# Will this change to a Trainium2 kernel pass its check?

The kernel runs 4 model parts in a row (eva02, gmlpl, whispd, pythia410) on the 8 cores of one Trainium2 chip. It is written with Tile and Bass and kept as a source tree under src/, which a build step joins into one file. The check builds it, runs it in the instruction-level simulator with the race detector on, and compares the outputs with a reference. The source before the change passes.

## The change

~~~diff
--- a/src/eva02/front.py
+++ b/src/eva02/front.py
@@ -27,6 +27,7 @@
 class Tables:
     def __init__(self, env, s, p, k):
         self.env, self.s, self.p, self.k = env, s, p, k
+        self.rows_turned = p.cols.turn_pe(env, k.ident, s)
     def expand(self):
         nc, p, s = self.env.nc, self.p, self.s
         self.expanded = []
@@ -37,22 +38,21 @@
                 t = s.pool(nc.gpsimd.tensor_copy(dst, src))
             self.expanded.append(t)
         s.keep(t, p.cs)
-    def turn(self):
+    def turn(self, ready):
         nc, p, s = self.env.nc, self.p, self.s
-        ps, free = self.env.arena.bank16(6, c.TOKENS), None
         for i in range(2):
-            wait(nc.tensor, self.expanded[i], free)
+            ps = self.env.arena.bank16(6 + i, c.TOKENS)
+            wait(nc.tensor, self.expanded[i], ready[6 + i])
             for j in range(c.SLOTS):
                 tr = nc.tensor.transpose(ps[:, j * 128:(j + 1) * 128], p.csx[:, i, j, :], self.k.ident[:])
             u = s.pe(tr)
-            wait(nc.scalar, u)
+            wait(nc.vector, u)
             table = (p.cos, p.sin)[i]
-            free = s.act(nc.scalar.copy(table[:, :c.TOKENS].rearrange("p (t s) -> p s t", s=c.SLOTS), ps.rearrange("p (s t) -> p s t", s=c.SLOTS)))
-            wait(nc.gpsimd, free)
+            t = s.dve(nc.vector.tensor_copy(table[:, :c.TOKENS].rearrange("p (t s) -> p s t", s=c.SLOTS), ps.rearrange("p (s t) -> p s t", s=c.SLOTS)))
+            wait(nc.gpsimd, t)
             self.done = s.pool(nc.gpsimd.tensor_copy(table[:, c.TOKENS:], table[:, :128]))
+        self.copied = t
         s.keep(u, p.csx)
-        wait(nc.tensor, free)
-        self.rows_turned = p.cols.turn_pe(self.env, self.k.ident, s)
     def columns(self):
         nc, p, s = self.env.nc, self.p, self.s
         s.keep(s.dve(nc.vector.tensor_copy(p.ga[:], p.ga16[:])), p.ga16)
--- a/src/eva02/steps.py
+++ b/src/eva02/steps.py
@@ -8,11 +8,13 @@
     pairs, a = env.arena.pairs, env.arena
     w, wb = p.w["a"], p.w["b"]
     with Section(env, "eva_front") as s:
+        warm(env, s, k, 10)
         tabs = front.Tables(env, s, p, k)
-        warm(env, s, k, 10)
-        normed = front.norm(env, s, p, {0: tabs.expand, 1: tabs.turn, 4: tabs.columns})
+        normed = front.norm(env, s, p, {4: tabs.columns})
+        tabs.expand()
         ready = front.turn(env, s, p, k, normed, tabs)
         raw, qraw = front.keys_queries(env, s, p, w, ready)
+        tabs.turn(ready)
         kr = front.Rotation(env, s, p, p.raw[:], p.kk[:], slice(0, c.TOKENS), a.pair(2, front.HALF), p.turnsin[0][:])
         qa = front.Rotation(env, s, p, w.raw[:], w.q[:], slice(0, 256), a.bank(3, 256), p.turnsin[1][:, :256])
         qb = front.Rotation(env, s, p, wb.raw[:], wb.q[:], slice(256, 640), a.bank(1, 384), p.turnsin[0][:, :384])
@@ -25,7 +27,7 @@
         kr.sine()
         qa.add()
         kr.add()
-        vdone = front.values(env, s, p, None, ready)
+        vdone = front.values(env, s, p, tabs.copied, ready)
         qb.swap(qbraw)
         qb.cosine(qbraw, tabs.done)
         qb.sine(kr.done)
~~~

## Review

The change moves the table transposes to after the key and query projections and swaps the Scalar engine for the Vector engine. What does front.py hold for norm, Tables and the start of turn before the change?

~~~text
$ cat -n src/eva02/front.py | sed -n '1,80p'
1	from concourse.mybir import AluOpType as Alu
2	from concourse.mybir import ActivationFunctionType as Act
3	from src.common.norm import row_apply, row_stats
4	from src.common.section import wait
5	from src.common.warm import warm
6	from src.eva02 import config as c
7	ON_ACT = (1, 3, 5)
8	HALF = c.TOKENS // 2
9	def norm(env, s, p, beside):
10	    nc, out = env.nc, []
11	    for i in range(c.SLOTS):
12	        buf = p.ln1[i]
13	        t = row_stats(env, s, buf, p.x[i][:], c.EPS)
14	        if i < c.SLOTS - 1:
15	            wait(nc.vector, buf.aggregated)
16	            u = s.dve(nc.vector.tensor_scalar(out=buf.mv[:, 0:1], in0=buf.mv[:, 0:1], scalar1=-1.0, scalar2=None, op0=Alu.mult))
17	            wait(nc.gpsimd, t, u)
18	            t = s.pool(nc.gpsimd.tensor_tensor(out=buf.mv[:, 0:1], in0=buf.mv[:, 0:1], in1=buf.mv[:, 1:2], op=Alu.mult))
19	            wait(nc.scalar, t)
20	            out.append(s.act(nc.scalar.activation(out=p.xn[i][:], in_=p.x[i][:], func=Act.Identity, scale=buf.mv[:, 1:2], bias=buf.mv[:, 0:1])))
21	            s.keep(out[-1], buf.mv)
22	        else:
23	            out.append(row_apply(env, s, buf, p.xn[i][:], p.x[i][:], t))
24	        if i in beside:
25	            beside[i]()
26	    return out
27	class Tables:
28	    def __init__(self, env, s, p, k):
29	        self.env, self.s, self.p, self.k = env, s, p, k
30	    def expand(self):
31	        nc, p, s = self.env.nc, self.p, self.s
32	        self.expanded = []
33	        for i in range(2):
34	            for two in range(2):
35	                dst = p.csx[:, i].rearrange("p s (h e two) -> p s h e two", h=c.HEADS, two=2)[:, :, :, :, two]
36	                src = p.cs[:, i].unsqueeze(2).to_broadcast([128, c.SLOTS, c.HEADS, 32])
37	                t = s.pool(nc.gpsimd.tensor_copy(dst, src))
38	            self.expanded.append(t)
39	        s.keep(t, p.cs)
40	    def turn(self):
41	        nc, p, s = self.env.nc, self.p, self.s
42	        ps, free = self.env.arena.bank16(6, c.TOKENS), None
43	        for i in range(2):
44	            wait(nc.tensor, self.expanded[i], free)
45	            for j in range(c.SLOTS):
46	                tr = nc.tensor.transpose(ps[:, j * 128:(j + 1) * 128], p.csx[:, i, j, :], self.k.ident[:])
47	            u = s.pe(tr)
48	            wait(nc.scalar, u)
49	            table = (p.cos, p.sin)[i]
50	            free = s.act(nc.scalar.copy(table[:, :c.TOKENS].rearrange("p (t s) -> p s t", s=c.SLOTS), ps.rearrange("p (s t) -> p s t", s=c.SLOTS)))
51	            wait(nc.gpsimd, free)
52	            self.done = s.pool(nc.gpsimd.tensor_copy(table[:, c.TOKENS:], table[:, :128]))
53	        s.keep(u, p.csx)
54	        wait(nc.tensor, free)
55	        self.rows_turned = p.cols.turn_pe(self.env, self.k.ident, s)
56	    def columns(self):
57	        nc, p, s = self.env.nc, self.p, self.s
58	        s.keep(s.dve(nc.vector.tensor_copy(p.ga[:], p.ga16[:])), p.ga16)
59	        ct = p.cols.turn_dve(self.env, s, self.rows_turned)
60	        wait(nc.vector, ct)
61	        self.bq8 = s.dve(nc.vector.tensor_scalar(out=p.bq8[:], in0=p.cols("b_q"), scalar1=0.125, scalar2=None, op0=Alu.mult))
62	        pairs = p.rot[:].rearrange("p (e two) -> p e two", two=2)
63	        ident = self.k.ident[:].rearrange("p (e two) -> p e two", two=2)
64	        nc.vector.tensor_scalar_mul(pairs[:, :, 0], ident[:, :, 1], -1.0)
65	        self.free = s.dve(nc.vector.tensor_copy(pairs[:, :, 1], ident[:, :, 0]))
66	def turn(env, s, p, k, normed, tables):
67	    nc, a = env.nc, env.arena
68	    turned = [None] * c.KT
69	    def block(kt, i):
70	        tr = nc.tensor.transpose(a.bank16(kt, c.TOKENS)[:, i * 128:(i + 1) * 128], p.xn[i][:, kt::c.KT], k.ident[:])
71	        if i == c.SLOTS - 1:
72	            turned[kt] = s.pe(tr)
73	    for i in range(c.SLOTS):
74	        wait(nc.tensor, normed[i])
75	        for kt in range(6):
76	            block(kt, i)
77	        if i < c.SLOTS - 1:
78	            warm(env, s, k, 3)
79	    wait(nc.tensor, tables.free)
80	    for kt in (6, 7):
~~~

These lines show the old Tables.turn using bank16(6) with a wait on its own reader, and the turned rows read by columns. The block turn uses bank16(kt). What do the rest of turn, keys_queries, values and Rotation read, write and wait on?

~~~text
$ cat -n src/eva02/front.py | sed -n '79,158p'
79	    wait(nc.tensor, tables.free)
80	    for kt in (6, 7):
81	        for i in range(c.SLOTS):
82	            block(kt, i)
83	    ready = []
84	    for kt in range(c.KT):
85	        ps, g, b = a.bank16(kt, c.TOKENS), p.ga[:, 0, kt:kt + 1], p.ga[:, 1, kt:kt + 1]
86	        if kt in ON_ACT:
87	            wait(nc.scalar, turned[kt], tables.free)
88	            ready.append(s.act(nc.scalar.activation(out=p.ht[:, kt, :], in_=ps, func=Act.Identity, scale=g, bias=b)))
89	        else:
90	            wait(nc.vector, turned[kt])
91	            ready.append(s.dve(nc.vector.tensor_scalar(out=p.ht[:, kt, :], in0=ps, scalar1=g, scalar2=b, op0=Alu.mult, op1=Alu.add)))
92	    s.keep(turned[-1], *p.x, *p.xn)
93	    s.keep(ready, p.ga)
94	    return ready
95	def keys_queries(env, s, p, w, ready):
96	    nc, a = env.nc, env.arena
97	    ps, pq = a.pair(0, HALF), a.bank(2, w.n * 128)
98	    t0 = w.slots[0] * 128
99	    for kt in range(c.KT):
100	        wait(nc.tensor, ready[:3], ready[kt])
101	        for h in range(2):
102	            mm = nc.tensor.matmul(ps[:, h, :], lhsT=p.wk[:, kt, :], rhs=p.ht[:, kt, h * HALF:(h + 1) * HALF], start=kt == 0, stop=kt == c.KT - 1)
103	        if kt == c.KT - 1:
104	            t = s.pe(mm)
105	        mm = nc.tensor.matmul(pq, lhsT=p.wq[:, kt, :], rhs=p.ht[:, kt, t0:t0 + w.n * 128], start=kt == 0, stop=kt == c.KT - 1)
106	    wait(nc.scalar, t)
107	    raw = s.act(nc.scalar.activation(out=p.raw[:].rearrange("p (h n) -> p h n", h=2), in_=ps, func=Act.Identity, bias=p.cols("b_k")))
108	    wait(nc.vector, s.pe(mm))
109	    qraw = s.dve(nc.vector.tensor_scalar(out=w.raw[:], in0=pq, scalar1=p.cols("b_q"), scalar2=0.125, op0=Alu.add, op1=Alu.mult))
110	    return raw, qraw
111	class Rotation:
112	    def __init__(self, env, s, p, src, dst, cols, ps, tmp):
113	        self.env, self.s, self.p, self.src, self.dst, self.cols, self.ps, self.tmp = env, s, p, src, dst, cols, ps, tmp
114	        self.two, self.table = len(ps.shape) == 3, slice(cols.start + 128, cols.stop + 128)
115	    def view(self, t):
116	        return t.rearrange("p (h n) -> p h n", h=2) if self.two else t
117	    def swap(self, raw, free=None):
118	        nc = self.env.nc
119	        wait(nc.tensor, raw, free)
120	        if self.two:
121	            for h in range(2):
122	                mm = nc.tensor.matmul(self.ps[:, h, :], lhsT=self.p.rot[:], rhs=self.src[:, h * HALF:(h + 1) * HALF], start=True, stop=True)
123	        else:
124	            mm = nc.tensor.matmul(self.ps, lhsT=self.p.rot[:], rhs=self.src, start=True, stop=True)
125	        self.swapped = self.s.pe(mm)
126	    def cosine(self, raw, tables, on_pool=False):
127	        nc = self.env.nc
128	        engine, mark = (nc.gpsimd, self.s.pool) if on_pool else (nc.vector, self.s.dve)
129	        wait(engine, raw, tables)
130	        self.first = mark(engine.tensor_tensor(out=self.dst, in0=self.src, in1=self.p.cos[:, self.table], op=Alu.mult))
131	    def sine(self, before=None):
132	        nc = self.env.nc
133	        wait(nc.vector, self.swapped, before)
134	        self.read = self.s.dve(nc.vector.tensor_tensor(out=self.view(self.tmp), in0=self.ps, in1=self.view(self.p.sin[:, self.table]), op=Alu.mult))
135	    def add(self):
136	        wait(self.env.nc.vector, self.first, self.read)
137	        self.done = self.s.dve(self.env.nc.vector.tensor_tensor(out=self.dst, in0=self.dst, in1=self.tmp, op=Alu.add))
138	        return self.done
139	def queries(env, s, p, w, bank, free, ready):
140	    nc = env.nc
141	    t0, n = w.slots[0] * 128, w.n * 128
142	    ps = env.arena.bank(bank, n)
143	    wait(nc.tensor, free, ready)
144	    for kt in range(c.KT):
145	        mm = nc.tensor.matmul(ps, lhsT=p.wq[:, kt, :], rhs=p.ht[:, kt, t0:t0 + n], start=kt == 0, stop=kt == c.KT - 1)
146	    wait(nc.scalar, s.pe(mm))
147	    return s.act(nc.scalar.activation(out=w.raw[:], in_=ps, func=Act.Identity, scale=0.125, bias=p.bq8[:]))
148	def values(env, s, p, free, ready):
149	    nc, a = env.nc, env.arena
150	    wait(nc.tensor, free, ready)
151	    for i in range(c.SLOTS):
152	        ps = a.bank(6 + i // 4, 512)[:, (i % 4) * 128:(i % 4 + 1) * 128]
153	        for kt in range(c.KT):
154	            mm = nc.tensor.matmul(ps, lhsT=p.ht[:, kt, i * 128:(i + 1) * 128], rhs=p.wv[:, kt, :], start=kt == 0, stop=kt == c.KT - 1)
155	        if i == 3:
156	            t = s.pe(mm)
157	    wait(nc.scalar, t)
158	    a1 = s.act(nc.scalar.copy(p.v[:, 0:4, :].rearrange("p i e -> p (i e)"), a.bank(6)))
~~~

The lines of front.py up to 80 show the transposes and their banks. The order in which Rotation, values and the other stages are issued sits in the step file named in the change. What order and which waits does steps.py give for the front section?

~~~text
$ cat -n src/eva02/steps.py | sed -n '1,70p'
1	from src.common import shared_stats
2	from src.common.rows import turn_slots
3	from src.common.section import Section, wait
4	from src.common.warm import warm
5	from src.eva02 import config as c
6	from src.eva02 import ffn, front, own
7	def project(env, k, p):
8	    pairs, a = env.arena.pairs, env.arena
9	    w, wb = p.w["a"], p.w["b"]
10	    with Section(env, "eva_front") as s:
11	        tabs = front.Tables(env, s, p, k)
12	        warm(env, s, k, 10)
13	        normed = front.norm(env, s, p, {0: tabs.expand, 1: tabs.turn, 4: tabs.columns})
14	        ready = front.turn(env, s, p, k, normed, tabs)
15	        raw, qraw = front.keys_queries(env, s, p, w, ready)
16	        kr = front.Rotation(env, s, p, p.raw[:], p.kk[:], slice(0, c.TOKENS), a.pair(2, front.HALF), p.turnsin[0][:])
17	        qa = front.Rotation(env, s, p, w.raw[:], w.q[:], slice(0, 256), a.bank(3, 256), p.turnsin[1][:, :256])
18	        qb = front.Rotation(env, s, p, wb.raw[:], wb.q[:], slice(256, 640), a.bank(1, 384), p.turnsin[0][:, :384])
19	        qa.swap(qraw, ready)
20	        kr.swap(raw, ready)
21	        qbraw = front.queries(env, s, p, wb, 0, raw, None)
22	        kr.cosine(raw, None, on_pool=True)
23	        qa.cosine(qraw, tabs.done)
24	        qa.sine()
25	        kr.sine()
26	        qa.add()
27	        kr.add()
28	        vdone = front.values(env, s, p, None, ready)
29	        qb.swap(qbraw)
30	        qb.cosine(qbraw, tabs.done)
31	        qb.sine(kr.done)
32	        qb.add()
33	        s.keep(kr.done, p.raw, p.kk)
34	        s.keep(qa.done, w.raw, w.q)
35	        s.keep(qb.done, wb.raw, wb.q)
36	        s.keep(s.now("pe"), p.ht, p.wk, p.wq, p.wv, p.rot, k.ident)
37	        s.keep(vdone, p.v, pairs[3], pairs[4])
38	        s.keep([qb.read, qbraw], pairs[0])
39	        s.keep([qa.read, qraw], pairs[1])
40	        s.keep(kr.read, pairs[2])
41	        s.keep(qb.done, *p.turnsin, p.cos, p.sin, p.cols.cols)
42	        s.keep(vdone, p.cols.cols, p.bq8)
43	def columns(env, k, *sets):
44	    with Section(env, "columns") as s:
45	        free = None
46	        for cols in sets:
47	            wait(env.nc.tensor, free)
48	            free = cols.turn(env, k.ident, s)
49	            s.keep(free, cols.cols, env.arena.pairs[3])
50	def attend(env, pipe, rounds=None):
51	    with Section(env, "eva_attend") as s:
52	        pipe.use(s)
53	        pipe.run(rounds) if rounds else pipe.finish()
54	def own_rows(env, k, p, wave, pair, idle=0):
55	    with Section(env, f"eva_own_{wave}") as s:
56	        env.fill.idle(s, idle)
57	        own.after_attention(env, s, p, k, p.w[wave], pair if isinstance(pair, int) else pair.take()[0])
58	def gate(env, k, p, wave, slots=None, idle=0):
59	    w, pairs = p.w[wave], env.arena.pairs
60	    slots = range(w.n) if slots is None else slots
61	    with Section(env, f"eva_gate_{wave}") as s:
62	        env.fill.idle(s, idle)
63	        ready = None
64	        if 0 in slots:
65	            ready = turn_slots(env, s, k, w.rows, w.ht, (4, 5, 6), p.cols2, "g_m", "b_m", (1, 3, 5))
66	            s.keep(ready[-3:], pairs[2], pairs[3])
67	            s.keep(ready, p.cols2.cols)
68	        used = {}
69	        for i in slots:
70	            used[i] = ffn.gate_slot(env, s, p, k, w, i, i % 2, ready if i == slots[0] else None, used.get(i - 2, [None])[0])
~~~

The step file shows rotations on bank 3, pair 2 and bank 1, queries on bank 0, and releases at lines 33 to 42; front.py line 152 puts values on banks 6 and 7. Hazards: banks 6 and 7, the unwaited turn_pe, later csx and cs release, table readers, semaphore counts. Where are these tiles allocated and read?

~~~text
$ grep -rnE 'csx|\bcs\b|turn_pe|turn_dve|turnsin|\.cos\b|\.sin\b|def (bank|bank16|pair)\b' src
src/common/arena.py:40:    def bank(self, i, n=512, rows=128):
src/common/arena.py:42:    def bank16(self, i, n=1024, rows=128):
src/common/arena.py:44:    def pair(self, i, n=512, rows=128):
src/common/columns.py:21:    def turn_pe(self, env, ident, s):
src/common/columns.py:25:    def turn_dve(self, env, s, turned):
src/common/columns.py:31:        return self.turn_dve(env, s, self.turn_pe(env, ident, s))
src/pythia410/plan.py:25:        self.cs = t("p_cs", [c.B, 2, c.ROT])
src/pythia410/cache.py:25:    nc.gpsimd.tensor_scalar(out=p.tab[:, :, 0:2, :], in0=p.cs[:].unsqueeze(2).to_broadcast(both), scalar1=0.125, scalar2=None, op0=Alu.mult)
src/pythia410/cache.py:26:    nc.gpsimd.tensor_copy(p.tab[:, :, 2:4, :], p.cs[:].unsqueeze(2).to_broadcast(both))
src/pythia410/load.py:13:    small = p.cols.loads() + [(p.cs, p.cs[:, i, :], env.ins["pythia410_" + n][0].partition_broadcast(c.B)) for i, n in enumerate(("cos", "sin"))]
src/eva02/front.py:35:                dst = p.csx[:, i].rearrange("p s (h e two) -> p s h e two", h=c.HEADS, two=2)[:, :, :, :, two]
src/eva02/front.py:36:                src = p.cs[:, i].unsqueeze(2).to_broadcast([128, c.SLOTS, c.HEADS, 32])
src/eva02/front.py:39:        s.keep(t, p.cs)
src/eva02/front.py:46:                tr = nc.tensor.transpose(ps[:, j * 128:(j + 1) * 128], p.csx[:, i, j, :], self.k.ident[:])
src/eva02/front.py:49:            table = (p.cos, p.sin)[i]
src/eva02/front.py:53:        s.keep(u, p.csx)
src/eva02/front.py:55:        self.rows_turned = p.cols.turn_pe(self.env, self.k.ident, s)
src/eva02/front.py:59:        ct = p.cols.turn_dve(self.env, s, self.rows_turned)
src/eva02/front.py:130:        self.first = mark(engine.tensor_tensor(out=self.dst, in0=self.src, in1=self.p.cos[:, self.table], op=Alu.mult))
src/eva02/front.py:134:        self.read = self.s.dve(nc.vector.tensor_tensor(out=self.view(self.tmp), in0=self.ps, in1=self.view(self.p.sin[:, self.table]), op=Alu.mult))
src/eva02/plan.py:13:        self.cs = t("e_cs", [128, 2, c.SLOTS, 32])
src/eva02/plan.py:14:        self.csx = t("e_csx", [128, 2, c.SLOTS, 128])
src/eva02/plan.py:19:        self.turnsin = [t("e_turnsin0", [128, c.TOKENS])]
src/eva02/plan.py:31:        self.cos = t("e_cos", [128, c.TOKENS + 128])
src/eva02/plan.py:32:        self.sin = t("e_sin", [128, c.TOKENS + 128])
src/eva02/plan.py:34:        self.turnsin.append(t("e_turnsin1", [128, 384]))
src/eva02/steps.py:16:        kr = front.Rotation(env, s, p, p.raw[:], p.kk[:], slice(0, c.TOKENS), a.pair(2, front.HALF), p.turnsin[0][:])
src/eva02/steps.py:17:        qa = front.Rotation(env, s, p, w.raw[:], w.q[:], slice(0, 256), a.bank(3, 256), p.turnsin[1][:, :256])
src/eva02/steps.py:18:        qb = front.Rotation(env, s, p, wb.raw[:], wb.q[:], slice(256, 640), a.bank(1, 384), p.turnsin[0][:, :384])
src/eva02/steps.py:41:        s.keep(qb.done, *p.turnsin, p.cos, p.sin, p.cols.cols)
src/eva02/load.py:8:    tables = [(p.cs, p.cs[:, i], s("eva02_" + n).rearrange("(p s) e -> p s e", p=128)) for i, n in enumerate(("cos", "sin"))]
~~~

The imports of front.py at line 4 name src.common.section for wait. How does Section count increments per engine, how does keep hold a tile, and what happens at the start and end of a section?

~~~text
$ cat -n src/common/section.py | sed -n '1,80p'
1	from collections import namedtuple
2	Tick = namedtuple("Tick", "line n")
3	class Line:
4	    def __init__(self, tc, name, step=1):
5	        self.sem, self.step, self.n = tc.alloc_semaphore(name), step, 0
6	    def mark(self, inst):
7	        inst.then_inc(self.sem, self.step)
8	        self.n += self.step
9	        return Tick(self, self.n)
10	    @property
11	    def now(self):
12	        return Tick(self, self.n)
13	def flat(ticks):
14	    for t in ticks:
15	        if isinstance(t, (list, tuple)) and not isinstance(t, Tick):
16	            yield from flat(t)
17	        elif t is not None:
18	            yield t
19	def wait(engine, *ticks):
20	    top = {}
21	    for t in flat(ticks):
22	        if t.n > top.get(t.line, 0):
23	            top[t.line] = t.n
24	    for line, n in top.items():
25	        engine.wait_ge(line.sem, n)
26	class Section:
27	    def __init__(self, env, name):
28	        self.env, self.name, self.done = env, name, {}
29	        self.lines, self.kept, self.bank7 = env.lines, {}, None
30	    def __enter__(self):
31	        for line in self.lines.values():
32	            line.n = 0
33	        self.guard = self.env.tc.tile_critical(name=self.name, done=self.done)
34	        self.guard.__enter__()
35	        return self
36	    def __exit__(self, *error):
37	        if error[0] is None:
38	            for (_, line), (tensor, n) in self.kept.items():
39	                self.done.setdefault((line.sem, n), []).append(tensor[:])
40	            for line in self.lines.values():
41	                if line.n:
42	                    self.done.setdefault((line.sem, line.n), [])
43	        return self.guard.__exit__(*error)
44	    def pe(self, inst):
45	        return self.lines["pe"].mark(inst)
46	    def act(self, inst):
47	        return self.lines["act"].mark(inst)
48	    def dve(self, inst):
49	        return self.lines["dve"].mark(inst)
50	    def pool(self, inst):
51	        return self.lines["pool"].mark(inst)
52	    def now(self, name):
53	        return self.lines[name].now
54	    def keep(self, ticks, *tensors):
55	        for tick in flat([ticks]):
56	            for tensor in tensors:
57	                key = tensor.name, tick.line
58	                if tick.n > self.kept.get(key, (None, 0))[1]:
59	                    self.kept[key] = tensor, tick.n
~~~

Section resets its per-engine counts at entry and hands the kept ticks of each tensor to tile_critical at exit. The eva02 plan places e_cs, e_csx, e_cos and e_sin at lines 13 to 32. In which order and from which zone does the plan take them?

~~~text
$ cat -n src/eva02/plan.py | sed -n '1,66p'
1	from src.common.arena import BF16, F32
2	from src.common.columns import Columns
3	from src.common.norm import NormBuffers, STATS
4	from src.eva02 import config as c
5	class Plan:
6	    def __init__(self, env, k):
7	        a, s = env.arena, env.src
8	        t = a["front"].take
9	        self.x = [t(f"e_x{i}", [128, c.D]) for i in range(c.SLOTS)]
10	        self.xn = [t(f"e_xn{i}", [128, c.D]) for i in range(c.SLOTS)]
11	        self.ht = t("e_ht", [128, c.KT, c.TOKENS])
12	        self.wk, self.wq, self.wv = (t(f"e_w{n}", [128, c.KT, c.COLS]) for n in "kqv")
13	        self.cs = t("e_cs", [128, 2, c.SLOTS, 32])
14	        self.csx = t("e_csx", [128, 2, c.SLOTS, 128])
15	        self.ga16 = t("e_ga16", [128, 2, c.KT])
16	        self.ga = t("e_ga", [128, 2, c.KT], F32)
17	        self.raw = t("e_rawk", [128, c.TOKENS])
18	        self.ln1 = [NormBuffers(a["front"], f"e_ln1_{i}", 128, c.D, k.power) for i in range(c.SLOTS)]
19	        self.turnsin = [t("e_turnsin0", [128, c.TOKENS])]
20	        a["front"].rewind()
21	        self.wgu = t("e_wgu", [128, c.KT, 2, c.FF])
22	        self.wdown = t("e_wdown", [c.FFW, c.FFK, c.D])
23	        t = a["main"].take
24	        self.brow = [None, t("e_brow1", [1, c.D])]
25	        self.bgu = t("e_bgu", [1, 2, c.FF])
26	        self.silu = [t(f"e_silu{i}", [128, c.FF]) for i in range(2)]
27	        vec = [(n, s("eva02_" + n), 128) for n in ("g_m", "b_m")] + [(n, s("eva02_" + n), c.FFW) for n in ("g_hid", "b_hid")]
28	        self.cols2 = Columns(env, a["main"], "e2", 6, vec)
29	        env.main_free = a["main"].at
30	        self.brow[0] = t("e_brow0", [1, c.D])
31	        self.cos = t("e_cos", [128, c.TOKENS + 128])
32	        self.sin = t("e_sin", [128, c.TOKENS + 128])
33	        self.rot = t("e_rot", [128, 128])
34	        self.turnsin.append(t("e_turnsin1", [128, 384]))
35	        self.bq8 = t("e_bq8", [128, 1], F32)
36	        self.kk = t("e_kk", [128, c.TOKENS])
37	        self.v = t("e_v", [128, c.SLOTS, c.COLS])
38	        self.neg = [t(f"e_neg{i}", [128, 1], F32) for i in range(2)]
39	        self.sum = [t(f"e_sum{i}", [128, 1], F32) for i in range(2)]
40	        self.p = [t(f"e_p{i}", [128, c.TOKENS]) for i in range(2)]
41	        self.pt = [t(f"e_pt{i}", [128, c.TOKENS]) for i in range(2)]
42	        self.wo = t("e_wo", [128, c.D])
43	        self.w = {w: Wave(env, a["wave_" + w], k, w) for w in c.WAVES}
44	        self.cols = Columns(env, a["main"], "e", 6, [(n, s("eva02_" + n), 128) for n in ("b_q", "b_k", "b_v")])
45	class Wave:
46	    def __init__(self, env, zone, k, w):
47	        t, n, own = zone.take, len(c.WAVES[w]), c.own_rows(w)
48	        self.name, self.slots, self.own, self.n = w, c.WAVES[w], own, n
49	        self.land = t(f"e_land_{w}", [128, n, c.D])
50	        self.rows = t(f"e_rows_{w}", [128, n, c.D])
51	        self.ht = t(f"e_ht2_{w}", [128, c.KT, n * 128])
52	        self.part = t(f"e_part_{w}", [128, n, c.D])
53	        self.raw = t(f"e_raw_{w}", [128, n * 128])
54	        self.q = t(f"e_q_{w}", [128, n * 128])
55	        self.mixt = t(f"e_mixt_{w}", [128, n * 128])
56	        self.xo = t(f"e_xo_{w}", [own, c.D])
57	        self.x1 = t(f"e_x1_{w}", [own, c.D], F32)
58	        self.xn = t(f"e_xn2_{w}", [own, c.D])
59	        self.ln = NormBuffers(zone, f"e_ln2_{w}", own, c.D, k.power)
60	        self.hid = t(f"e_hid_{w}", [128, n, c.FF])
61	        self.hst = t(f"e_hst_{w}", [128, n, STATS], F32)
62	        self.st_rows = t(f"e_str_{w}", [n * STATS, 128], F32)
63	        self.st_all = t(f"e_sta_{w}", [n * STATS, 8, 128], F32)
64	        self.mv = t(f"e_mv_{w}", [128, n, 2], F32)
65	        self.hidt = t(f"e_hidt_{w}", [c.FFW, c.FFK, n * 128])
66	        self.out = env.arena["link"].take(f"e_out_{w}", [own, c.D])
~~~

The methods bank, bank16 and pair are in arena.py, where the earlier list placed them at lines 40 to 44. Which pair holds each bank?

~~~text
$ cat -n src/common/arena.py | sed -n '1,45p'
1	from concourse import mybir
2	BF16, F32, U8 = mybir.dt.bfloat16, mybir.dt.float32, mybir.dt.uint8
3	WIDTH = {BF16: 2, F32: 4, U8: 1}
4	BASE = 16512
5	TOP = 229312
6	HOME = (0, 0, 1, 1, 2, 2, 3, 4)
7	class Zone:
8	    def __init__(self, nc, name, start, end):
9	        self.nc, self.name, self.start, self.end, self.at, self.high = nc, name, start, end, start, start
10	    def take(self, name, shape, dtype=BF16):
11	        size = WIDTH[dtype]
12	        for n in shape[1:]:
13	            size *= n
14	        size = (size + 31) // 32 * 32
15	        assert self.at + size <= self.end, f"zone {self.name}: {name} needs {size} bytes, {self.end - self.at} left"
16	        tensor = self.nc.alloc_sbuf_tensor_at(name, list(shape), dtype, offset=self.at)
17	        self.at += size
18	        self.high = max(self.high, self.at)
19	        return tensor
20	    def rewind(self, to=None):
21	        self.at = self.start if to is None else to
22	class Arena:
23	    def __init__(self, nc, zones):
24	        self.nc = nc
25	        assert nc.sbuf_base <= BASE
26	        self.slab = nc.alloc_sbuf_tensor("arena", [128, TOP - nc.sbuf_base], U8)
27	        at, self.zones = BASE, {}
28	        for name, size in zones:
29	            self.zones[name] = Zone(nc, name, at, at + size)
30	            at += size
31	        assert at <= TOP, f"zones reach {at - TOP} bytes past the end"
32	        self.pairs = [nc.alloc_psum_tensor(f"banks{i}", [128, 1 + (i < 3), 512], F32) for i in range(5)]
33	    def __getitem__(self, name):
34	        return self.zones[name]
35	    def span(self, name, first, last):
36	        self.zones[name] = Zone(self.nc, name, self.zones[first].start, self.zones[last].end)
37	        return self.zones[name]
38	    def homes(self, banks):
39	        return [self.pairs[i] for i in sorted({HOME[b] for b in banks})]
40	    def bank(self, i, n=512, rows=128):
41	        return self.pairs[HOME[i]][:rows, i % 2 if i < 6 else 0, :n]
42	    def bank16(self, i, n=1024, rows=128):
43	        return self.pairs[HOME[i]][:].bitcast(BF16)[:rows, i % 2 if i < 6 else 0, :n]
44	    def pair(self, i, n=512, rows=128):
45	        return self.pairs[i][:rows, :, :n]
~~~

turn_pe is now called in the constructor of Tables, ahead of anything else from it, and the list showed it at line 21 of columns.py. Which bank does turn_pe write, what does it read and which waits does it carry?

~~~text
$ cat -n src/common/columns.py | sed -n '1,36p'
1	from src.common.arena import BF16, F32
2	from src.common.section import wait
3	class Columns:
4	    def __init__(self, env, zone, prefix, bank, vectors):
5	        self.first, n, self.widths = {}, 0, {}
6	        for name, ap, width in vectors:
7	            self.first[name], self.widths[name] = n, width
8	            n += ap.shape[0] // width
9	        assert n <= 128
10	        self.rows = zone.take(f"{prefix}_rows", [n, 128], BF16)
11	        self.cols = zone.take(f"{prefix}_cols", [128, n], F32)
12	        self.n, self.bank, self.vectors = n, bank, vectors
13	    def clear(self, env):
14	        env.nc.vector.memset(self.rows[:], 0.0)
15	    def loads(self):
16	        out = []
17	        for name, ap, width in self.vectors:
18	            k, at = ap.shape[0] // width, self.first[name]
19	            out.append((self.rows, self.rows[at:at + k, :width], ap.rearrange("(k w) -> k w", w=width)))
20	        return out
21	    def turn_pe(self, env, ident, s):
22	        t = s.pe(env.nc.tensor.transpose(env.arena.bank16(self.bank, self.n), self.rows[:], ident[:self.n, :self.n]))
23	        s.keep(t, ident, self.rows)
24	        return t
25	    def turn_dve(self, env, s, turned):
26	        wait(env.nc.vector, turned)
27	        t = s.dve(env.nc.vector.tensor_copy(self.cols[:], env.arena.bank16(self.bank, self.n)))
28	        s.keep(t, self.cols)
29	        return t
30	    def turn(self, env, ident, s):
31	        return self.turn_dve(env, s, self.turn_pe(env, ident, s))
32	    def block(self, name, n):
33	        return self.cols[:, self.first[name]:self.first[name] + n]
34	    def __call__(self, name, j=0, rows=None):
35	        at = self.first[name] + j
36	        return self.cols[:rows or self.widths[name], at:at + 1]
~~~

norm in front.py calls row_stats and row_apply, and the change removes Pool and Tensor work between its slots. Which engines and ticks do row_stats and row_apply use?

~~~text
$ cat -n src/common/norm.py | sed -n '1,50p'
1	from concourse.mybir import AluOpType as Alu
2	from src.common.arena import F32
3	from src.common.section import wait
4	STATS = 6
5	def chunks(n, most=512):
6	    parts = -(-n // most)
7	    while n % parts:
8	        parts += 1
9	    return parts, n // parts
10	class NormBuffers:
11	    def __init__(self, zone, name, rows, n, power):
12	        self.power = power
13	        parts, _ = chunks(n)
14	        self.rows = rows
15	        self.st = zone.take(f"{name}_st", [rows, parts, STATS], F32)
16	        self.mv = zone.take(f"{name}_mv", [rows, 2], F32)
17	def power(env, s, x, eps, power, ready):
18	    nc = env.nc
19	    wait(nc.gpsimd, ready)
20	    wait(nc.gpsimd, s.pool(nc.gpsimd.tensor_scalar(out=x, in0=x, scalar1=eps, scalar2=None, op0=Alu.add)))
21	    return s.pool(nc.gpsimd.tensor_tensor(out=x, in0=x, in1=power, op=Alu.pow))
22	def row_stats(env, s, buf, src, eps, ready=None):
23	    nc = env.nc
24	    if not isinstance(src, list):
25	        parts, width = chunks(src.shape[-1])
26	        src = [(src[:, i * width:(i + 1) * width], ready) for i in range(parts)]
27	    buf.read = []
28	    for i, (piece, tick) in enumerate(src):
29	        wait(nc.vector, tick)
30	        t = s.dve(nc.vector.bn_stats(out=buf.st[:, i, :], in_=piece))
31	        buf.read.append(t)
32	    wait(nc.vector, t)
33	    t = buf.aggregated = s.dve(nc.vector.bn_aggr(out=buf.mv[:], in_=buf.st[:]))
34	    t = power(env, s, buf.mv[:, 1:2], eps, buf.power[:buf.rows, :], t)
35	    s.keep(t, buf.st, buf.power)
36	    return t
37	def row_apply(env, s, buf, out, src, ready, free=None):
38	    nc = env.nc
39	    wait(nc.vector, ready, free)
40	    t = s.dve(nc.vector.tensor_scalar(out=out, in0=src, scalar1=buf.mv[:, 0:1], scalar2=buf.mv[:, 1:2], op0=Alu.subtract, op1=Alu.mult))
41	    s.keep(t, buf.mv)
42	    return t
43	def row_norm(env, s, bufs, jobs, eps):
44	    stats, out = [], []
45	    for i, (src, _, ready) in enumerate(jobs):
46	        stats.append(row_stats(env, s, bufs[i], src, eps, ready))
47	        if i:
48	            out.append(row_apply(env, s, bufs[i - 1], jobs[i - 1][1], jobs[i - 1][0], stats[i - 1]))
49	    out.append(row_apply(env, s, bufs[len(jobs) - 1], jobs[-1][1], jobs[-1][0], stats[-1]))
50	    return out
~~~

HOME puts bank 6 in pairs[3] and bank 7 in pairs[4]. A new hazard: kr.cosine on Pool with tables None reads the cos tail that Pool itself wrote shortly before, while power at norm.py line 20 waits on its own Pool tick. Do the docs call same-engine accesses ordered?

~~~text
$ grep -rnE 'same engine|same-engine|in.order|pipelin|race detect|race_detect' docs
(library or docs, not printed)
~~~

The docs search pointed to 04-gpsimd-engine.md line 145, about unwaited pairs on Pool. Does the page order a Pool read behind the Pool write before it?

~~~text
$ cat -n docs/trainium-docs/engines/04-gpsimd-engine.md | sed -n '120,150p'
(library or docs, not printed)
~~~

The Pool page warns that an unwaited Pool pair is reported, in a case of different cores. The source has Pool waiting on its own tick at norm.py line 20 and front.py line 17, while kr.cosine passes None. The docs search also pointed to 01-bass.md line 203 on same-engine waits. What does that page require of one engine's own results?

~~~text
$ cat -n docs/trainium-docs/programming-models/01-bass.md | sed -n '170,222p'
(library or docs, not printed)
~~~

Line 203 of 01-bass.md says that waits within one engine are often needed; the Pool page asks for one where an instruction reads partitions that a different core wrote in the Pool instruction just before it. The detector's exact rule stays open. Does the check report the unwaited cos tail on Pool?

## Verdict

1. The change moves expand behind norm and Tables.turn behind keys_queries, gives each table its bank, and copies on Vector.
2. Banks 6 and 7: HOME puts them in pairs[3] and pairs[4]. The transposes wait for ready[6] and ready[7]; values waits for tabs.copied, the second Vector tick, which counts the first too. Closed.
3. turn_pe writes bank 6 first; turn_dve waits for its tick, and front.py line 79 holds the blocks of bank 6 behind tables.free. Closed.
4. Sine and Vector cosine: qa.cosine waits for tabs.done, the last Pool tick of Tables.turn, ahead of kr.sine and qb. Closed.
5. Cycle: expand waits on nothing later, and the Tensor, Vector, Pool chain of turn runs forward. No cycle was found. csx and cs keep their ticks.
6. cos tail: Pool writes cos[TOKENS:TOKENS + 128] at line 52, and kr.cosine on Pool reads 128 to TOKENS + 128 with tables None. Before, turn ran at slot 1, and later slots made Pool wait on its own later ticks (norm.py line 20). Now only the Vector tick of the second table and raw from Scalar lie between; neither follows the cos tail's tick. Issue order alone remains.
7. For raw Bass, the Pool page asks for a semaphore wait where another Q7 core wrote the partitions read in the Pool instruction just before; the detector's rule for equal partitions was not seen. Likely it reports the pair.

Forecast: data race.

## The check

~~~text
tile_stack_eva02_gmlpl_whispd_pythia410.py: 48 modules, 2346 lines
E   concourse.bass_interp.WorkerRaceCondition: Worker process crashed during simulation: 1 (exit code 1), 2 (exit code 1), 3 (exit code 1), 4 (exit code 1), 5 (exit code 1), 6 (exit code 1), 7 (exit code 1), 8 (exit code 1)
E   Worker 1 raised bass_rust.RaceCondition: Single-core race (core 0)
E   READ(timed_kernel/e_cos_154) without proper synchronization with prior op WRITE(timed_kernel/e_cos_154) which is Pool instruction #29, but this READ is only synchronized with Pool instructions through #28.
E   Prior Instruction I-661 :  PL TensorCopy wait:S[line_dve]>=31 out=[dt.bfloat16@timed_kernel/e_cos_154_set+640:[[768, 128], [1, 128]]] in=[dt.bfloat16@timed_kernel/e_cos_154_set:[[768, 128], [1, 128]]]  update:S[line_pool]++1 layer=timed_kernel
E   Current Instruction I-692 :  PL TensorTensor wait:S[line_act]>=8 out=[dt.bfloat16@timed_kernel/e_kk_159_set:[[640, 128], [1, 640]]] in=[dt.bfloat16@timed_kernel/e_rawk_133_set:[[640, 128], [1, 640]], dt.bfloat16@timed_kernel/e_cos_154_set+128:[[768, 128], [1, 640]]] op=AluOpType.mult  update:S[line_pool]++1 layer=timed_kernel
E   Prior WRITE AP: PhysicalAccessPattern(ap=[[768, 128], [1, 128]], offset=640, dtype=dt.bfloat16, dynamic_ap_info=None, memref='timed_kernel/e_cos_154', memsetref='timed_kernel/e_cos_154_set', shape_register=None, bass_ap=None)
E   Current READ AP: PhysicalAccessPattern(ap=[[768, 128], [1, 640]], offset=128, dtype=dt.bfloat16, dynamic_ap_info=None, memref='timed_kernel/e_cos_154', memsetref='timed_kernel/e_cos_154_set', shape_register=None, bass_ap=None)
E   Shadow view of prior WRITE:293
E   Shadow view of current READ:320
E   Prior Instruction Traceback:
E     File "test_sim_stack_eva02_gmlpl_whispd_pythia410.py", line 1161, in test_tile_stack_eva02_gmlpl_whispd_pythia410
E       _rtest()
E     File "test_sim_stack_eva02_gmlpl_whispd_pythia410.py", line 867, in test_tile_stack_eva02_gmlpl_whispd_pythia410
E       _ret = tile_stack_eva02_gmlpl_whispd_pythia410_kernel(tc, ins, outs)
E     File "src/main.py:9, in tile_stack_eva02_gmlpl_whispd_pythia410_kernel
E       schedule__run(tc, ins, outs)
E     File "src/schedule.py:164, in schedule__run
E       schedule__program(env, k, stream, e, g, w, q)
E     File "src/schedule.py:40, in schedule__program
E       eva02_steps__project(env, k, e)
E     File "src/eva02/steps.py:17, in eva02_steps__project
E       tabs.turn(ready)
E     File "src/eva02/front.py:53, in turn
E       self.done = s.pool(nc.gpsimd.tensor_copy(table[:, eva02_config__TOKENS:], table[:, :128]))
E   Current Instruction Traceback:
E     File "test_sim_stack_eva02_gmlpl_whispd_pythia410.py", line 1161, in test_tile_stack_eva02_gmlpl_whispd_pythia410
E       _rtest()
E     File "test_sim_stack_eva02_gmlpl_whispd_pythia410.py", line 867, in test_tile_stack_eva02_gmlpl_whispd_pythia410
E       _ret = tile_stack_eva02_gmlpl_whispd_pythia410_kernel(tc, ins, outs)
E     File "src/main.py:9, in tile_stack_eva02_gmlpl_whispd_pythia410_kernel
E       schedule__run(tc, ins, outs)
E     File "src/schedule.py:164, in schedule__run
E       schedule__program(env, k, stream, e, g, w, q)
E     File "src/schedule.py:40, in schedule__program
E       eva02_steps__project(env, k, e)
E     File "src/eva02/steps.py:24, in eva02_steps__project
E       kr.cosine(raw, None, on_pool=True)
E     File "src/eva02/front.py:130, in cosine
E       self.first = mark(engine.tensor_tensor(out=self.dst, in0=self.src, in1=self.p.cos[:, self.table], op=eva02_front__Alu.mult))
E   caused by RuntimeError: in instruction I-692: OpDebugInfo(OpDebugInfoData { op_name: None, tensorizer_id: None, filename: Some("tile_stack_eva02_gmlpl_whispd_pythia410.py"), lineno: Some(1125), bass_funcname: Some("eva02_front__Rotation.cosine"), kernel_name: Some("test_tile_stack_eva02_gmlpl_whispd_pythia410:timed_kernel"), 
E   (The other workers' errors are in this exception's `raised`, and on stderr.)
1 failed
~~~

## Finding the cause

The check answered that the cos tail on Pool is a data race: the read in kr.cosine knows Pool instructions through #28, and the write is #29. Does a wait on tabs.done, the Pool tick of the sin tail behind that write, order the read?

The message names the write of e_cos by Pool instruction #29, the TensorCopy at front.py line 53 with output offset 640 and 128 columns, and the read by the TensorTensor of kr.cosine, offset 128 and 640 columns, so columns 640 to 768 overlap. The read waits for line_act 8 alone, and in this run the race detector did not count Pool's issue order as completion of that write. Before the change, turn ran at slot 1 of norm, and the later slots made Pool wait for its own later ticks at norm.py line 20, which covered the tail. The new line tabs.turn(ready) in steps.py puts the tail copies, in Pool's own order, directly ahead of kr.cosine(raw, None, on_pool=True), without such a wait. tabs.done is the later Pool tick, of the sin tail, so its count includes the cos tail.

~~~diff
--- a/src/eva02/steps.py
+++ b/src/eva02/steps.py
@@ -21,7 +21,7 @@
         qa.swap(qraw, ready)
         kr.swap(raw, ready)
         qbraw = front.queries(env, s, p, wb, 0, raw, None)
-        kr.cosine(raw, None, on_pool=True)
+        kr.cosine(raw, tabs.done, on_pool=True)
         qa.cosine(qraw, tabs.done)
         qa.sine()
         kr.sine()
~~~

The race on e_cos likely goes away, because Pool now waits for its own tick of the second tail copy before the key cosine. No cycle is likely, since that tick comes from an earlier Pool instruction. The check likely passes with the outputs unchanged.

~~~text
tile_stack_eva02_gmlpl_whispd_pythia410.py: 48 modules, 2346 lines
Relative error of output 0 in the simulator: 5.331e-03
Relative error of output 1 in the simulator: 6.437e-03
Relative error of output 2 in the simulator: 7.844e-03
Relative error of output 3 in the simulator: 8.276e-03
1 passed
~~~

## Why

In the changed kernel, Pool writes columns 640 up to 768 of e_cos in Tables.turn (front.py), and kr.cosine, also on Pool, then reads columns 128 up to 768. That read waited only for line_act 8; the RaceCondition calls it synchronized with Pool instructions through #28, while the write is #29. Before the change, turn ran at slot 1 of norm, and later slots made Pool wait for its own later ticks at norm.py line 20. Passing tabs.done, the Pool tick of the later sin tail, to kr.cosine in steps.py was the sole edit, and the check then passed.

In these versions, the Pool read of the e_cos tail failed with issue order alone behind the Pool write, and held where Pool had first waited for its own tick of a later Pool instruction.

Read before the verdict: src/eva02/front.py:1-80, src/eva02/front.py:79-158, src/eva02/steps.py:1-70, src/common/section.py:1-80, src/eva02/plan.py:1-66, src/common/arena.py:1-45, src/common/columns.py:1-36, src/common/norm.py:1-50, docs/trainium-docs/engines/04-gpsimd-engine.md:120-150, docs/trainium-docs/programming-models/01-bass.md:170-222.
